# Will this change to a Trainium2 kernel pass its check?

The kernel runs 3 model parts in a row (sdxl, openelm, qwen317) on the 8 cores of one Trainium2 chip. It is written with Tile and Bass and kept as a source tree under src/, which a build step joins into one file. The check builds it, runs it in the instruction-level simulator with the race detector on, and compares the outputs with a reference. The source before the change passes.

## The change

~~~diff
--- /dev/null
+++ b/src/common/outputs.py
@@ -0,0 +1,20 @@
+from concourse import mybir
+from concourse.replica_groups import get_cc_xor_peer_info
+from src.common.exchange import ALL
+ARMS = 256
+def peer_of_arm(arm):
+    rank, node = arm.logical % 8, int(arm) // 128
+    return rank, rank and get_cc_xor_peer_info(arm.logical, rank, node_id_4=node)
+def to_rank_zero(k, dst, src):
+    with k.tc.collective(replica_groups=ALL, shared_outs=[dst[:]], sems=1, stream="outputs") as cc:
+        (recv,) = cc.sems
+        for arm in k.tc.SwitchCoreId([mybir.EngineType.Pool], n=ARMS):
+            rank, peer = peer_of_arm(arm)
+            if rank:
+                cc.remote_dma(dst[:, rank, :], src[:], remote_sem=recv, pid=peer.peer_pid, routing_id=peer.peer_routing_id,
+                              dma_engine_mask=peer.peer_dma_mask)
+            else:
+                cc.wait_entry_barrier(synchronizes=[])
+                engines = [get_cc_xor_peer_info(arm.logical + r, r, node_id_4=int(arm) // 128).peer_dma_mask.bit_count() for r in range(1, 8)]
+                cc.wait_inc(recv, sum(engines), acquire=[dst[:]])
+
--- a/src/main.py
+++ b/src/main.py
@@ -21,9 +21,9 @@
     for table in (consts.REGIONS, s_plan.REGIONS, e_plan.REGIONS, q_plan.REGIONS):
         t.place_all(table)
     stream = Stream(k, s_loads.loads(k) | e_loads.loads(k) | q_loads.loads(k))
-    stream.go("x", "qkv", "mem", "wo")
+    stream.go("x", "qkv", "mem", "wo", "wcq")
+    consts.make(k)
     setup.load(k, tables.small_loads(k))
-    consts.make(k)
     k.pool.memset(t["mixS"][:], 0.0)
     intake.run(k)
     consts.make_more(k)
@@ -31,9 +31,10 @@
     with section(k, "self") as s:
         attn.run(s, ln1.run(s))
     attn.exchange(k)
+    k.pool.memset(t["y0R"][:], 0.0)
     cross_kv.run(k)
     cross_kv.exchange(k)
-    stream.go("wcq", "wco", "gate", hold=["mixR", "ckR", "cvR"])
+    stream.go("wco", "gate", hold=["mixR", "ckR", "cvR"])
     rows.run(k)
     ffn.gather(k)
     stream.go("up", "down", "e_qkv", "e_wo", hold=["h3R"])
@@ -42,7 +43,7 @@
     hand_over.run(k)
     e_qkv.exchange(k)
     hand_over.copy_out(k)
-    stream.go("e_up", "e_down", hold=["kvR", "y0R"])
+    stream.go("e_up", "e_down", hold=["kvR"])
     e_attn.run(k)
     e_ffn.gather(k)
     stream.go("q_up", "q_down", hold=["e_hR"])
--- a/src/openelm/hand_over.py
+++ b/src/openelm/hand_over.py
@@ -1,6 +1,6 @@
-from src.common.exchange import all_gather
 from src.common.kernel import Act
 from src.common.order import section
+from src.common.outputs import to_rank_zero
 from src.openelm import qkv
 from src.openelm.rows import intake
 from src.sdxl import ffn
@@ -19,10 +19,11 @@
         s.finished(s.pool, *(t[x] for x in ("e_q5", "e_tmp", "e_tab")))
 def copy_out(k):
     t = k.t
-    all_gather(k, [(t["y0R"][:], t["y0"][:])], "outputs")
+    to_rank_zero(k, t["y0R"], t["y0"])
     out = k.outs[0].rearrange("(h r u) (c f) -> c h u r f", h=2, r=8, c=2)
     for c in range(2):
         for h in range(2):
-            p0 = 64 * c + 32 * h
-            k.act.dma_start(out=out[c, h], in_=t["y0R"][p0:p0 + 32])
+            rows = slice(64 * c + 32 * h, 64 * c + 32 * h + 32)
+            k.act.dma_start(out=out[c, h, :, 1:8], in_=t["y0R"][rows, 1:8])
+            k.act.dma_start(out=out[c, h, :, 0], in_=t["y0"][rows])
 
--- a/src/qwen317/ffn.py
+++ b/src/qwen317/ffn.py
@@ -3,6 +3,7 @@
 from src.common.exchange import ALL, all_gather, send
 from src.common.kernel import Act, Alu
 from src.common.order import section
+from src.common.outputs import to_rank_zero
 def gains(s):
     t = s.k.t
     src = t["q_hR"][:].rearrange("p r (j q n) -> p j q r n", j=4, q=3)
@@ -84,8 +85,10 @@
         s.finished(pe, t["identf"], t["resid"], t["permQ"], t["q_rsR"])
         s.finished(act, t["y2"], k.pair[1])
         s.finished(dve, t["y2"], k.pair[1])
-    send(k, [(t["y2R"][32 * q:32 * q + 16], t["y2"][32 * q:32 * q + 16], "repeat", "R p f -> S p R f", {}) for q in range(4)], [t["y2R"][:]])
+    to_rank_zero(k, t["y2R"], t["y2"])
     out = k.outs[2].rearrange("(r v) (q f) -> q v r f", r=8, q=4)
     for q in range(4):
-        (k.sp, k.act)[q % 2].dma_start(out=out[q], in_=t["y2R"][32 * q:32 * q + 16])
+        rows = slice(32 * q, 32 * q + 16)
+        (k.act, k.sp)[q % 2].dma_start(out=out[q, :, 0], in_=t["y2"][rows])
+        (k.sp, k.act)[q % 2].dma_start(out=out[q, :, 1:8], in_=t["y2R"][rows, 1:8])
 
--- a/src/qwen317/intake.py
+++ b/src/qwen317/intake.py
@@ -1,5 +1,5 @@
-from src.common.exchange import all_gather
 from src.common.order import section
+from src.common.outputs import to_rank_zero
 from src.common.quarter import pick, rms_turn
 from src.openelm import ffn
 PIECES = [(0, 0, 0, 0, 384), (0, 384, 1, 0, 128), (1, 0, 1, 128, 256), (1, 256, 2, 0, 256),
@@ -26,10 +26,11 @@
         s.finished(dve, *(t[x] for x in ("q_xn", "ste", "resid")), *k.pair[0:3])
 def copy_out(k):
     t = k.t
-    all_gather(k, [(t["y1R"][:], t["y1"][:])], "outputs")
+    to_rank_zero(k, t["y1R"], t["y1"])
     out = k.outs[1].rearrange("(h r v) (q f) -> q h v r f", h=2, r=8, q=4)
     for q in range(4):
         for h in range(2):
-            p0 = 32 * q + 16 * h
-            k.act.dma_start(out=out[q, h], in_=t["y1R"][p0:p0 + 16])
+            rows = slice(32 * q + 16 * h, 32 * q + 16 * h + 16)
+            k.act.dma_start(out=out[q, h, :, 1:8], in_=t["y1R"][rows, 1:8])
+            k.act.dma_start(out=out[q, h, :, 0], in_=t["y1"][rows])
 
--- a/src/sdxl/plan.py
+++ b/src/sdxl/plan.py
@@ -19,7 +19,7 @@
     ("cvR", 143872, [128, 8, 160], BF16, "s_ckv", "s_rows"),
     ("h3R", 146432, [128, 8, 640], BF16, "s_ag", "s_ffn"),
     ("rsR", 156672, [128, 8, 640], BF16, "s_rs", "e_in"),
-    ("y0R", 166912, [128, 8, 640], BF16, "e_kv", "q_in"),
+    ("y0R", 166912, [128, 8, 640], BF16, "s_ckv", "q_in"),
     *((f"x{j}", 156672 + 2560 * j, [128, 1280], BF16, "setup", "s_self") for j in range(4)),
     *((f"xn{j}", 166912 + 2560 * j, [128, 1280], BF16, "s_self", "s_self") for j in range(4)),
     ("junk", 146432, [128, 1280], BF16, "s_self", "s_self"),
~~~

## Review

The diff replaces two gathers on stream "outputs" and one send without a stream name by to_rank_zero, and lets the placement of y0R start at step s_ckv instead of e_kv. Which lines of src/ name y0R, y1R, y2R, the stream "outputs" or a collective, and where do they sit?

~~~text
$ grep -rnE 'y0R|y1R|y2R|"outputs"|collective\(|\bALL\b|SwitchCoreId|wait_entry_barrier|wait_inc' src
src/main.py:45:    stream.go("e_up", "e_down", hold=["kvR", "y0R"])
src/sdxl/plan.py:22:    ("y0R", 166912, [128, 8, 640], BF16, "e_kv", "q_in"),
src/qwen317/intake.py:29:    all_gather(k, [(t["y1R"][:], t["y1"][:])], "outputs")
src/qwen317/intake.py:34:            k.act.dma_start(out=out[q, h], in_=t["y1R"][p0:p0 + 16])
src/qwen317/plan.py:9:    ("y2R", 166912, [128, 8, 512], BF16, "end", "end"),
src/qwen317/ffn.py:3:from src.common.exchange import ALL, all_gather, send
src/qwen317/ffn.py:87:    send(k, [(t["y2R"][32 * q:32 * q + 16], t["y2"][32 * q:32 * q + 16], "repeat", "R p f -> S p R f", {}) for q in range(4)], [t["y2R"][:]])
src/qwen317/ffn.py:90:        (k.sp, k.act)[q % 2].dma_start(out=out[q], in_=t["y2R"][32 * q:32 * q + 16])
src/common/exchange.py:1:ALL = [list(range(8))]
src/common/exchange.py:3:    with k.tc.collective(replica_groups=ALL, shared_outs=acquire, sems=1, stream=stream) as cc:
src/common/exchange.py:8:        cc.wait_inc(recv, inc, acquire=acquire)
src/openelm/hand_over.py:22:    all_gather(k, [(t["y0R"][:], t["y0"][:])], "outputs")
src/openelm/hand_over.py:27:            k.act.dma_start(out=out[c, h], in_=t["y0R"][p0:p0 + 32])
src/openelm/plan.py:18:    ("y1R", 166912, [128, 8, 384], BF16, "q_ag", "q_sum"),
~~~

The grep showed y0R, y1R and y2R all at offset 166912 and a single collective call, at src/common/exchange.py:3, which the new to_rank_zero resembles. How does the old helper at exchange.py:1-8 arrange its sends, barrier and count, and which entry wait does it contain?

~~~text
$ cat -n src/common/exchange.py | sed -n '1,60p'
1	ALL = [list(range(8))]
2	def send(k, sends, acquire, stream=None):
3	    with k.tc.collective(replica_groups=ALL, shared_outs=acquire, sems=1, stream=stream) as cc:
4	        (recv,) = cc.sems
5	        inc = 0
6	        for dst, src, kind, pattern, sizes in sends:
7	            inc += cc.remote_dma_broadcast_einops(dst, src, remote_sem=recv, sizes=sizes or None, **{kind: pattern})
8	        cc.wait_inc(recv, inc, acquire=acquire)
9	def all_gather(k, pairs, stream=None):
10	    send(k, [(dst, src, "repeat", "R p f -> S p R f", {}) for dst, src in pairs], [dst for dst, _ in pairs], stream)
11	def scatter_sums(k, dst, tiles, parts):
12	    rows = 16 * parts
13	    sends = [(dst[rows * m:rows * m + rows].rearrange_multi_partition("(c t) r f -> c t r f", c=parts), src[:], "rearrange",
14	              "R (S t) (c f) -> S c t R f", dict(c=parts)) for m, src in enumerate(tiles)]
15	    send(k, sends, [dst[:]])
~~~

exchange.py:2-8 showed one semaphore, broadcast sends and a wait on the sum, with no entry wait written out. The new helper calls wait_entry_barrier only on rank 0. Where does lib/concourse define the entry wait, remote_dma, wait_inc, the stream argument and get_cc_xor_peer_info?

~~~text
$ grep -rnE 'entry_barrier|def remote_dma|def wait_inc|def collective|def get_cc_xor_peer_info|class SwitchCoreId|def SwitchCoreId|shared_outs' lib/concourse
(library or docs, not printed)
~~~

The search in lib/concourse placed the collective object in tile.py, with wait_inc at 727, an entry-wait helper used at 938 and 949, and the broadcast at 952. Which wait does a plain remote_dma get there, and on which engine, at tile.py 873-952?

~~~text
$ cat -n lib/concourse/tile.py | sed -n '873,952p'
(library or docs, not printed)
~~~

tile.py 873-950 showed, for a dma_start on the Pool queue, that the DMA takes the entry wait if no operation of the collective came before it in the basic block; remote_dma itself was not yet shown. Following wait_inc at tile.py:727 from the search result: do those lines show how acquire is treated?

~~~text
$ cat -n lib/concourse/tile.py | sed -n '722,801p'
(library or docs, not printed)
~~~

The new hunk ends in dma_start reads of y0R and y0 by the act queue and the diff reorders main.py. Which steps stand between the y0R zeroing after attn.exchange and its use, and which later steps follow copy_out in main.py 1-60?

~~~text
$ cat -n src/main.py | sed -n '1,60p'
1	from src.common import consts, setup
2	from src.common.kernel import Kernel
3	from src.common.order import section
4	from src.common.stream import Stream
5	from src.openelm import attn as e_attn, ffn as e_ffn, hand_over, loads as e_loads, plan as e_plan, qkv as e_qkv, tables
6	from src.qwen317 import ffn as q_ffn, intake as q_intake, loads as q_loads, plan as q_plan
7	from src.sdxl import attn, cross_kv, ffn, intake, ln1, loads as s_loads, plan as s_plan, rows
8	STEPS = ["setup", "s_self", "s_ckv", "s_mix", "s_rows", "s_ag", "s_ffn", "s_rs", "e_in", "e_kv", "e_attn", "e_ag", "e_ffn", "e_rs",
9	         "q_in", "q_ag", "q_ffn", "q_rs", "q_sum", "end"]
10	ALL8, FOUR = ("core_a", "core_b", "hbm"), ("core_a", "core_b")
11	def input_shard_spec():
12	    spec = {n: (None, FOUR) for n in ("sdxl_w_q", "sdxl_w_k", "sdxl_w_v")}
13	    for n in ("sdxl_w_ck", "sdxl_w_cv", "sdxl_w_gate", "sdxl_w_up", "openelm_w_gate", "openelm_w_up", "qwen317_w_gate", "qwen317_w_up"):
14	        spec[n] = (None, ALL8)
15	    for n in ("sdxl_w_down", "openelm_w_down", "qwen317_w_down"):
16	        spec[n] = (ALL8, None)
17	    return spec | {"sdxl_b_gate": (ALL8,), "sdxl_b_up": (ALL8,)}
18	def tile_stack_sdxl_openelm_qwen317_kernel(tc, ins, outs):
19	    k = Kernel(tc, ins, outs, STEPS)
20	    t = k.t
21	    for table in (consts.REGIONS, s_plan.REGIONS, e_plan.REGIONS, q_plan.REGIONS):
22	        t.place_all(table)
23	    stream = Stream(k, s_loads.loads(k) | e_loads.loads(k) | q_loads.loads(k))
24	    stream.go("x", "qkv", "mem", "wo")
25	    setup.load(k, tables.small_loads(k))
26	    consts.make(k)
27	    k.pool.memset(t["mixS"][:], 0.0)
28	    intake.run(k)
29	    consts.make_more(k)
30	    tables.make(k)
31	    with section(k, "self") as s:
32	        attn.run(s, ln1.run(s))
33	    attn.exchange(k)
34	    cross_kv.run(k)
35	    cross_kv.exchange(k)
36	    stream.go("wcq", "wco", "gate", hold=["mixR", "ckR", "cvR"])
37	    rows.run(k)
38	    ffn.gather(k)
39	    stream.go("up", "down", "e_qkv", "e_wo", hold=["h3R"])
40	    ffn.run(k)
41	    ffn.exchange(k)
42	    hand_over.run(k)
43	    e_qkv.exchange(k)
44	    hand_over.copy_out(k)
45	    stream.go("e_up", "e_down", hold=["kvR", "y0R"])
46	    e_attn.run(k)
47	    e_ffn.gather(k)
48	    stream.go("q_up", "q_down", hold=["e_hR"])
49	    e_ffn.run(k)
50	    e_ffn.exchange(k)
51	    q_intake.run(k)
52	    q_ffn.gather(k)
53	    q_ffn.run(k)
54	    q_ffn.exchange(k)
55	    q_intake.copy_out(k)
56	    q_ffn.finish(k)
~~~

main.py:53-56 showed q_ffn.exchange, then the y1 output, then finish with nothing named between the last two, so both output collectives now share stream "outputs" back to back, no full gather joining them. Hazards: entry counts, placement of wcq and y0R, unwritten receivers, setup order. Where does tile.py fix barrier semaphores per stream?

~~~text
$ grep -rnE 'alternate_barrier_sems|_meets_in_order|_waited_on_every_path|_key_of_signal_order|every core .*(wait|entry)|def wait_entry_barrier|def remote_dma\b|remote_dma\(' lib/concourse/tile.py
(library or docs, not printed)
~~~

The search placed remote_dma at tile.py:1108, wait_entry_barrier at 1200, and the rules for barrier sets near 2341-2417. Since both output collectives use one stream back to back, what do lines 2338-2416 require of a core that does not receive before the next collective on that stream may signal?

~~~text
$ cat -n lib/concourse/tile.py | sed -n '2338,2416p'
(library or docs, not printed)
~~~

tile.py:2363-2367 showed that a body whose transfers do not tie every core to every other needs alternate barrier sets, which to_rank_zero does not request. Placement of y0R and wcq remains open. Which src/ lines place tiles at offsets 140000-179999 or mention wcq, and for which steps?

~~~text
$ grep -rnE ', 1[4-7][0-9]{4}|wcq' src
src/main.py:36:    stream.go("wcq", "wco", "gate", hold=["mixR", "ckR", "cvR"])
src/sdxl/cross.py:9:    n = project(s, p, lambda i: t["h2T"][:, i, :], lambda i: t["s_wcq"][:, i, :], range(10))
src/sdxl/rows.py:30:        s.finished(s.pe, *(t[x] for x in ("mixR", "s_wo", "resid", "identf", "ident", "pair2", "h2T", "s_wcq", "s_wco", "ckR", "cq", "cqT", "ckT",
src/sdxl/plan.py:8:    ("s_wcq", 60160, [128, 10, 1280], BF16, "setup", "s_rows"),
src/sdxl/plan.py:18:    ("ckR", 141312, [128, 8, 160], BF16, "s_ckv", "s_rows"),
src/sdxl/plan.py:19:    ("cvR", 143872, [128, 8, 160], BF16, "s_ckv", "s_rows"),
src/sdxl/plan.py:20:    ("h3R", 146432, [128, 8, 640], BF16, "s_ag", "s_ffn"),
src/sdxl/plan.py:21:    ("rsR", 156672, [128, 8, 640], BF16, "s_rs", "e_in"),
src/sdxl/plan.py:22:    ("y0R", 166912, [128, 8, 640], BF16, "e_kv", "q_in"),
src/sdxl/plan.py:23:    *((f"x{j}", 156672 + 2560 * j, [128, 1280], BF16, "setup", "s_self") for j in range(4)),
src/sdxl/plan.py:24:    *((f"xn{j}", 166912 + 2560 * j, [128, 1280], BF16, "s_self", "s_self") for j in range(4)),
src/sdxl/plan.py:25:    ("junk", 146432, [128, 1280], BF16, "s_self", "s_self"),
src/sdxl/plan.py:28:    ("hT", 177152, [128, 10, 512], BF16, "s_self", "s_self"),
src/sdxl/plan.py:38:    ("ckvS", 146432, [128, 320], BF16, "s_ckv", "s_ckv"),
src/sdxl/plan.py:39:    ("ckT", 147456, [128, 10, 128], BF16, "s_rows", "s_rows"),
src/sdxl/plan.py:40:    ("c_xn", 150016, [128, 640], BF16, "s_rows", "s_rows"),
src/sdxl/plan.py:41:    ("h2T", 151296, [128, 10, 64], BF16, "s_rows", "s_rows"),
src/sdxl/plan.py:42:    ("cq", 152576, [128, 640], BF16, "s_rows", "s_rows"),
src/sdxl/plan.py:43:    ("cqT", 153856, [128, 10, 64], BF16, "s_rows", "s_rows"),
src/sdxl/plan.py:44:    ("cmT", 155136, [128, 10, 64], BF16, "s_rows", "s_rows"),
src/sdxl/plan.py:48:    ("f_xn", 177152, [128, 640], BF16, "s_rows", "s_rows"),
src/sdxl/plan.py:49:    ("h3S", 178432, [128, 10, 64], BF16, "s_rows", "s_ag"),
src/qwen317/plan.py:7:    ("q_hR", 152576, [128, 8, 192], BF16, "q_ag", "q_ffn"),
src/qwen317/plan.py:8:    ("q_rsR", 156672, [64, 8, 512], BF16, "q_rs", "q_sum"),
src/qwen317/plan.py:9:    ("y2R", 166912, [128, 8, 512], BF16, "end", "end"),
src/qwen317/plan.py:10:    ("q_xn", 177152, [128, 512], BF16, "q_in", "q_in"),
src/qwen317/plan.py:11:    ("q_hS", 178176, [128, 12, 16], BF16, "q_in", "q_ag"),
src/qwen317/plan.py:12:    ("q_hT", 179200, [128, 16, 128], BF16, "q_ffn", "q_ffn"),
src/openelm/plan.py:16:    ("e_hR", 146432, [128, 8, 384], BF16, "e_ag", "e_ffn"),
src/openelm/plan.py:17:    ("e_rsR", 156672, [128, 8, 384], BF16, "e_rs", "q_in"),
src/openelm/plan.py:18:    ("y1R", 166912, [128, 8, 384], BF16, "q_ag", "q_sum"),
src/openelm/plan.py:20:    ("e_xn", 177152, [128, 384], BF16, "e_in", "e_attn"),
src/openelm/plan.py:21:    ("e_hT", 178176, [128, 12, 32], BF16, "e_in", "e_in"),
src/openelm/plan.py:22:    ("e_q5", 179200, [96, 5, 64], F32, "e_in", "e_in"),
~~~

The placement table closed two questions: s_wcq at 60160 already lives from setup, and y0R, y1R and y2R lie alone at 166912 after xn in s_self. So y2R shares bytes with y1R and the longer y0R, not with q_rsR. Which actual barrier signalling, wait and check follow in tile.py 2417-2496?

~~~text
$ cat -n lib/concourse/tile.py | sed -n '2417,2496p'
(library or docs, not printed)
~~~

tile.py 2417-2496 showed the barrier set taken in turn with the option alone, and a first ready signal that is given the announced slots to wait for, the shared buffers to release and the token. q_ffn.exchange could still tie the cores if Pool ran it between the two outputs. What do the docs say on Pool order around a SwitchCoreId, block boundaries and untied bodies?

~~~text
$ grep -rnE 'SwitchCoreId|[Cc]ontrol flow|basic block|alternate_barrier|program order|tie every|earlier block|reorder' docs
(library or docs, not printed)
~~~

Those docs lines gave no ordering rule for Pool around a core switch. The adjacency seen at main.py:54-56 bears on the entry-count hazard. In src/qwen317/ffn.py, named by the diff, what does exchange send, and does finish contain any Pool work or all-core transfer ahead of the y2 output?

~~~text
$ cat -n src/qwen317/ffn.py | sed -n '30,92p'
30	        act.wait(pe, counts[a])
31	        dve.wait(act, act.did(act.eng.activation(t["q_sil"][:, a, :], k.pair[a][:, 0, 0:384], Act.Silu)))
32	        pe.wait(dve, dve.did(dve.eng.tensor_tensor(out=t["q_hn"][:, cols], in0=k.pair[a][:, 1, 0:384], in1=t["q_sil"][:, a, :], op=Alu.mult)))
33	        ps = k.pair[2][:, a, :].bitcast(BF16)[:, 0:384].rearrange("p (b n) -> p b n", b=3)
34	        for b in range(3):
35	            inst = pe.eng.transpose(ps[:, b, :], t["q_hn"][:, 384 * a + 128 * b:384 * a + 128 * b + 128], t["ident"][:, :])
36	        dve.wait(pe, pe.did(inst))
37	        done.append(dve.did(dve.eng.tensor_copy(t["q_hid"][:, 3 * a:3 * a + 3, :], ps)))
38	    products(0)
39	    products(1)
40	    hidden(0)
41	    hidden(1)
42	    return done
43	def down(s, hid):
44	    t, pe, act, dve = s.k.t, s.pe, s.act, s.dve
45	    for n in range(4):
46	        ps = s.k.pair[(3, 3, 0, 0)[n]][:, n % 2, :]
47	        for i in range(6):
48	            pe.wait(dve, hid[i // 3])
49	            inst = pe.eng.matmul(ps, t["q_hid"][:, i, :], t["q_wdn"][:, i, 512 * n:512 * n + 512], start=i == 0, stop=i == 5)
50	        c = pe.did(inst)
51	        lane, out = (dve, act)[n % 2], t[f"q_rsS{n}"]
52	        lane.wait(pe, c)
53	        s.ready(lane, lane.did(lane.eng.tensor_copy(out[:], ps) if lane is dve else lane.eng.copy(out[:], ps)), out)
54	def gather(k):
55	    t = k.t
56	    all_gather(k, [(t["q_hR"][:], t["q_hS"][:].rearrange("p a n -> p (a n)"))])
57	def run(k):
58	    t = k.t
59	    with section(k, "qwen_ffn") as s:
60	        s.act.eng.preload_act_table(Act.Silu)
61	        down(s, up(s, gains(s)))
62	        s.finished(s.pe, t["q_hT"], t["q_wg"], t["q_wu"], t["q_hn"], t["q_hid"], t["q_wdn"], t["ident"])
63	        s.finished(s.act, t["q_hR"], t["q_hT"], t["vecs1"], t["q_sil"], *k.pair)
64	        s.finished(s.dve, t["q_hR"], t["q_hT"], t["vecs1"], t["q_sil"], t["q_hn"], t["q_hid"], *k.pair)
65	def exchange(k):
66	    t = k.t
67	    rows = lambda n: t["q_rsR"][16 * n:16 * n + 16]
68	    send(k, [(rows(n), t[f"q_rsS{n}"][:], "rearrange", "R (S t) f -> S t R f", {}) for n in range(4)], [t["q_rsR"][:]])
69	def finish(k):
70	    t = k.t
71	    with section(k, "qwen_sum") as s:
72	        pe, act, dve = s.pe, s.act, s.dve
73	        p, counts = k.pair[1], []
74	        for b in range(2):
75	            pe.eng.matmul(p[:, b, 0:256], t["identf"][:, :], t["resid"][:, 256 * b:256 * b + 256], start=True, stop=False)
76	        for b in range(2):
77	            for r in range(8):
78	                inst = pe.eng.matmul(p[:, b, 0:256], t["permQ"][0:64, :], t["q_rsR"][:, r, 256 * b:256 * b + 256], start=False, stop=r == 7)
79	            counts.append(pe.did(inst))
80	        act.wait(pe, counts[0])
81	        act.did(act.eng.copy(t["y2"][:, 0:256], p[:, 0, 0:256]))
82	        dve.wait(pe, counts[1])
83	        dve.did(dve.eng.tensor_copy(t["y2"][:, 256:512], p[:, 1, 0:256]))
84	        s.finished(pe, t["identf"], t["resid"], t["permQ"], t["q_rsR"])
85	        s.finished(act, t["y2"], k.pair[1])
86	        s.finished(dve, t["y2"], k.pair[1])
87	    send(k, [(t["y2R"][32 * q:32 * q + 16], t["y2"][32 * q:32 * q + 16], "repeat", "R p f -> S p R f", {}) for q in range(4)], [t["y2R"][:]])
88	    out = k.outs[2].rearrange("(r v) (q f) -> q v r f", r=8, q=4)
89	    for q in range(4):
90	        (k.sp, k.act)[q % 2].dma_start(out=out[q], in_=t["y2R"][32 * q:32 * q + 16])
~~~

ffn.py 69-86 showed no collective inside finish: matmuls, two copies, then the y2 output at 87; the all-core exchange at 65-68 is traced before the y1 output. Pool's scheduled order, the setup and consts swap, remote_dma's own body and unwritten receivers remain unread. Which result does the check give for the changed kernel?

## Verdict

1. The change replaces the gathers of y0, y1 and the send of y2 by transfers from seven ranks to rank 0, with three bodies on stream "outputs".
2. Before, exchange.py:2-8 had every core send to and await every core, and y2 used the default stream (ffn.py:87).
3. Now ranks other than 0 receive nothing. tile.py:2363-2367 asks for alternate_barrier_sems when the transfers do not tie every core to every other; the diff does not pass it, so 2417-2421 leaves one barrier set.
4. The first ready signal (2482-2492) is given the announced slots to wait for and the shared buffer to release. y2R at 166912 overlaps y1R there, and q_rsR (156672 + 8 * 512 * 2 = 164864) ends below, so y1R and the longer y0R are the receivers that y2R shares bytes with.
5. main.py:54-56 places the all-core exchange before the y1 output, and ffn.py:69-86 has no collective between the y1 and y2 outputs. One rank can signal y2 while another still waits for y1's signals, so its wait can be met by a wrong increment. Between y0 and y1, the gathers in main.py:47-54 likely tie the cores.
6. Closed: s_wcq lives from setup (plan.py:8); the listed tiles leave y0R's bytes free after s_self.
7. Open: the setup and consts swap, the arrival count, unwritten y1R and y2R on other ranks, and Pool's scheduled order, which could put the exchange between the outputs. These weigh less.

Forecast: semaphore race.

## The check

~~~text
tile_stack_sdxl_openelm_qwen317.py: 34 modules, 1392 lines
E   concourse.bass_interp.WorkerRaceCondition: Worker process crashed during simulation: 1 (exit code 1), 2 (exit code 1), 3 (exit code 1), 4 (exit code 1), 5 (exit code 1), 6 (exit code 1), 7 (exit code 1), 8 (exit code 1)
E   Worker 1 raised bass_rust.SemaphoreRace: core 5 (I-2518) increments semaphore 254:monotonic_254 from 16 to 18 and is ordered neither after Pool (I-3626)'s wait for it >= 16 nor after core 2 (I-1666) (incremented it to 2), core 7 (I-1666) (incremented it to 4), core 0 (I-1666) (incremented it to 6), core 4 (I-1666) (incremented it to 8), core 6 (I-1666) (incremented it to 10), core 1 (I-1666) (incremented it to 12), core 5 (I-1666) (incremented it to 14), core 3 (I-1666) (incremented it to 16), which that wait counted: on hardware it may land first and be what that wait saw instead.
E   (The other workers' errors are in this exception's `raised`, and on stderr.)
1 failed
~~~

## Finding the cause

The run gave a SemaphoreRace on semaphore 254: core 5's second signal, 16 to 18, is unordered with a Pool wait for 16. The counts point at the first reuse of a barrier, likely y0 to y1. Which lines of check.log name I-3626, I-2518 and I-1666?

~~~text
$ grep -rnE 'I-3626|I-2518|I-1666|monotonic_254|src/|outputs\.py|hand_over|intake' check.log
31:bass_rust.SemaphoreRace: core 5 (I-2518) increments semaphore 254:monotonic_254 from 16 to 18 and is ordered neither after Pool (I-3626)'s wait for it >= 16 nor after core 2 (I-1666) (incremented it to 2), core 7 (I-1666) (incremented it to 4), core 0 (I-1666) (incremented it to 6), core 4 (I-1666) (incremented it t
47:bass_rust.SemaphoreRace: core 5 (I-2518) increments semaphore 254:monotonic_254 from 16 to 18 and is ordered neither after Pool (I-1677)'s wait for it >= 16 nor after core 3 (I-1666) (incremented it to 2), core 2 (I-1666) (incremented it to 4), core 7 (I-1666) (incremented it to 6), core 0 (I-1666) (incremented it t
64:bass_rust.SemaphoreRace: core 6 (I-2518) increments semaphore 254:monotonic_254 from 18 to 20 and is ordered neither after Pool (I-1672)'s wait for it >= 16 nor after core 2 (I-1666) (incremented it to 2), core 7 (I-1666) (incremented it to 4), core 0 (I-1666) (incremented it to 6), core 5 (I-1666) (incremented it t
80:bass_rust.SemaphoreRace: core 5 (I-2518) increments semaphore 254:monotonic_254 from 18 to 20 and is ordered neither after Pool (I-1669)'s wait for it >= 16 nor after core 2 (I-1666) (incremented it to 2), core 7 (I-1666) (incremented it to 4), core 0 (I-1666) (incremented it to 6), core 6 (I-1666) (incremented it t
96:bass_rust.SemaphoreRace: core 5 (I-2518) increments semaphore 254:monotonic_254 from 16 to 18 and is ordered neither after Pool (I-1675)'s wait for it >= 16 nor after core 2 (I-1666) (incremented it to 2), core 7 (I-1666) (incremented it to 4), core 0 (I-1666) (incremented it to 6), core 1 (I-1666) (incremented it t
112:bass_rust.SemaphoreRace: core 5 (I-2518) increments semaphore 254:monotonic_254 from 18 to 20 and is ordered neither after Pool (I-1676)'s wait for it >= 16 nor after core 2 (I-1666) (incremented it to 2), core 7 (I-1666) (incremented it to 4), core 0 (I-1666) (incremented it to 6), core 4 (I-1666) (incremented it 
128:bass_rust.SemaphoreRace: core 5 (I-2518) increments semaphore 254:monotonic_254 from 16 to 18 and is ordered neither after Pool (I-1671)'s wait for it >= 16 nor after core 2 (I-1666) (incremented it to 2), core 7 (I-1666) (incremented it to 4), core 0 (I-1666) (incremented it to 6), core 4 (I-1666) (incremented it 
144:bass_rust.SemaphoreRace: core 5 (I-2518) increments semaphore 254:monotonic_254 from 18 to 20 and is ordered neither after Pool (I-1670)'s wait for it >= 16 nor after core 7 (I-1666) (incremented it to 2), core 2 (I-1666) (incremented it to 4), core 0 (I-1666) (incremented it to 6), core 4 (I-1666) (incremented it 
159:E   Worker 1 raised bass_rust.SemaphoreRace: core 5 (I-2518) increments semaphore 254:monotonic_254 from 16 to 18 and is ordered neither after Pool (I-3626)'s wait for it >= 16 nor after core 2 (I-1666) (incremented it to 2), core 7 (I-1666) (incremented it to 4), core 0 (I-1666) (incremented it to 6), core 4 (I-16
~~~

Still unread is how the library keys alternate barrier sets on a named stream. The earlier search named the key function near tile.py:1857 and the mixed-use refusal at 1998. What do lines 1853-1930 say of the sets, the token and the turn for a named stream?

~~~text
$ cat -n lib/concourse/tile.py | sed -n '1853,1930p'
(library or docs, not printed)
~~~

The cure under study is the alternate barrier option in the helper. Bodies with and without it on the same groups and stream count apart (tile.py:2365-2366), so the users of the stream matter. Which lines of the changed src/ pass a stream name, open a collective or call to_rank_zero?

~~~text
$ grep -rnE 'stream=|"outputs"|to_rank_zero|collective\(|alternate_barrier' src
src/qwen317/intake.py:2:from src.common.outputs import to_rank_zero
src/qwen317/intake.py:29:    to_rank_zero(k, t["y1R"], t["y1"])
src/qwen317/ffn.py:6:from src.common.outputs import to_rank_zero
src/qwen317/ffn.py:88:    to_rank_zero(k, t["y2R"], t["y2"])
src/common/outputs.py:8:def to_rank_zero(k, dst, src):
src/common/outputs.py:9:    with k.tc.collective(replica_groups=ALL, shared_outs=[dst[:]], sems=1, stream="outputs") as cc:
src/common/exchange.py:2:def send(k, sends, acquire, stream=None):
src/common/exchange.py:3:    with k.tc.collective(replica_groups=ALL, shared_outs=acquire, sems=1, stream=stream) as cc:
src/common/exchange.py:9:def all_gather(k, pairs, stream=None):
src/openelm/hand_over.py:3:from src.common.outputs import to_rank_zero
src/openelm/hand_over.py:22:    to_rank_zero(k, t["y0R"], t["y0"])
~~~

check.log showed every listed worker failing on the same signals I-1666 and I-2518, to_rank_zero is the one user of "outputs" in that list, and alternate barriers get two sets per key. How does src/ allocate placed tiles, so that y1R's unwritten rows on other ranks may be judged?

~~~text
$ grep -rnE 'def place_all|def place|\.sbuf|alloc|add_manual_dep|def __getitem__|class .*:$|memset' src/common
src/common/arena.py:5:class Arena:
src/common/arena.py:8:        slab = nc.alloc_sbuf_tensor("arena", [128, SLAB // 4], F32)
src/common/arena.py:10:        self.pair = [nc.alloc_psum_tensor(f"pair{i}", [128, 2, 512], F32) for i in range(4)]
src/common/arena.py:11:    def place(self, name, offset, shape, dtype, first, last):
src/common/arena.py:22:        self.at[name] = self.nc.alloc_sbuf_tensor_at(name, list(shape), dtype, offset=self.base + offset)
src/common/arena.py:23:    def place_all(self, table):
src/common/arena.py:26:    def __getitem__(self, name):
src/common/banks.py:1:class Banks:
src/common/stream.py:4:class Stream:
src/common/stream.py:7:        self.sems = [k.tc.alloc_semaphore(f"stream{i}") for i in range(RING)]
src/common/order.py:2:class Lane:
src/common/order.py:17:class Section:
src/common/setup.py:15:    sem = k.tc.alloc_semaphore(name)
src/common/consts.py:28:        pool.memset(k.eps[e], e)
src/common/consts.py:29:    pool.memset(identf[:, :], 1.0)
src/common/consts.py:43:    pool.memset(t["permQ"][:, :], 0.0)
src/common/kernel.py:7:class Kernel:
src/common/kernel.py:13:        self.lanes = {n: Lane(n, e, tc.alloc_semaphore("lane_" + n)) for n, e in
~~~

Rank 0 sends nothing, so no transfer carries its entry wait. Do tile.py 1108-1180, found by the earlier search, show remote_dma taking the barrier wait in each arm?

~~~text
$ cat -n lib/concourse/tile.py | sed -n '1108,1187p'
(library or docs, not printed)
~~~

tile.py 1108-1139 showed remote_dma taking the once-per-block entry wait, and it is the one operation of a sending arm, so sending ranks wait for entry. The arena names each tile at an offset by arena.py:22. Do arena.py 1-40 order a placed tile after its forerunner and carry its bytes, which decides unwritten y1R rows?

~~~text
$ cat -n src/common/arena.py | sed -n '1,45p'
1	from concourse import mybir
2	F32, BF16 = mybir.dt.float32, mybir.dt.bfloat16
3	SLAB = 212480
4	SIZE = {F32: 4, BF16: 2}
5	class Arena:
6	    def __init__(self, nc, steps):
7	        self.nc, self.steps, self.regions, self.at = nc, steps, [], {}
8	        slab = nc.alloc_sbuf_tensor("arena", [128, SLAB // 4], F32)
9	        self.base = nc.lookup_mloc(slab).addr
10	        self.pair = [nc.alloc_psum_tensor(f"pair{i}", [128, 2, 512], F32) for i in range(4)]
11	    def place(self, name, offset, shape, dtype, first, last):
12	        size = SIZE[dtype]
13	        for n in shape[1:]:
14	            size *= n
15	        a, b = self.steps.index(first), self.steps.index(last)
16	        assert a <= b and name not in self.at, f"{name}: {first} comes after {last}, or a name used twice"
17	        assert offset % 32 == 0 and offset + size <= SLAB, f"{name}: [{offset}, {offset + size}) does not fit"
18	        for other, lo, hi, c, d in self.regions:
19	            clash = offset < hi and lo < offset + size and a <= d and c <= b
20	            assert not clash, f"{name} and {other} share bytes while both are live"
21	        self.regions.append((name, offset, offset + size, a, b))
22	        self.at[name] = self.nc.alloc_sbuf_tensor_at(name, list(shape), dtype, offset=self.base + offset)
23	    def place_all(self, table):
24	        for row in table:
25	            self.place(*row)
26	    def __getitem__(self, name):
27	        return self.at[name]
~~~

The alternate cure rests on the rank 0 arm also waiting for entry before the next signal on the stream. Do tile.py 1200-1240, which hold wait_entry_barrier, show that its wait executes on Pool under the collective's token?

~~~text
$ cat -n lib/concourse/tile.py | sed -n '1200,1240p'
(library or docs, not printed)
~~~

tile.py 1200-1209 showed wait_entry_barrier waiting on Pool under the token, so each arm waits for entry. arena.py names tiles at offsets with no clearing; unwritten y1R and y2R rows stay open. Does giving the outputs stream two barrier sets in turn cure the race reported by check.log?

check.log shows semaphore 254, an entry barrier, raised by eight signals I-1666 in steps of 2 to 16, then by core 5's I-2518 from 16 to 18. That second signal is ordered neither after worker 1's Pool wait I-3626 for 16 nor after the first signals. Those are the first two bodies on stream "outputs", likely y0 and y1. outputs.py:9 takes one barrier set, and each sending rank receives nothing, so a fast rank that has passed its own wait may signal the next body while another still waits. The old all-to-all transfer in exchange.py:2-8 tied every core to every other. The change set this off by putting to_rank_zero on that stream without alternate_barrier_sems, which tile.py:2363-2367 asks for.

~~~diff
--- a/src/common/outputs.py
+++ b/src/common/outputs.py
@@ -6,7 +6,7 @@
     rank, node = arm.logical % 8, int(arm) // 128
     return rank, rank and get_cc_xor_peer_info(arm.logical, rank, node_id_4=node)
 def to_rank_zero(k, dst, src):
-    with k.tc.collective(replica_groups=ALL, shared_outs=[dst[:]], sems=1, stream="outputs") as cc:
+    with k.tc.collective(replica_groups=ALL, shared_outs=[dst[:]], sems=1, stream="outputs", alternate_barrier_sems=True) as cc:
         (recv,) = cc.sems
         for arm in k.tc.SwitchCoreId([mybir.EngineType.Pool], n=ARMS):
             rank, peer = peer_of_arm(arm)
~~~

The kernel likely passes: y0 and y2 use one set and y1 the other, and a rank signals y2 after its y1 wait, which needs every rank's y1 signal and so every y0 wait. A bad read of unwritten y1R or y2R rows on the sending ranks is the remaining risk.

~~~text
tile_stack_sdxl_openelm_qwen317.py: 34 modules, 1392 lines
E   concourse.bass_interp.WorkerFailure: Worker process crashed during simulation: 2 (exit code 1), 3 (exit code 1), 4 (exit code 1), 5 (exit code 1), 6 (exit code 1), 7 (exit code 1), 8 (exit code 1)
E   Worker 2 raised RuntimeError: Attempt to read data for sbuf tensor timed_kernel/y1R_185 (id: 91) accessed memory that's potentially conflicting with
E     - timed_kernel/y0R_129 (debug: Some(OpDebugInfo(OpDebugInfoData { op_name: None, tensorizer_id: None, filename: Some("tile_stack_sdxl_openelm_qwen317.py"), lineno: Some(25), bass_funcname: Some("common_arena__Arena.place"), kernel_name: Some("test_tile_stack_sdxl_openelm_qwen317:timed_kernel"), 
E    [len(self.mem_ids) = 128]
E   caused by RuntimeError: in instruction I-2810: OpDebugInfo(OpDebugInfoData { op_name: None, tensorizer_id: None, filename: Some("tile_stack_sdxl_openelm_qwen317.py"), lineno: Some(853), bass_funcname: Some("qwen317_intake__copy_out"), kernel_name: Some("test_tile_stack_sdxl_openelm_qwen317:timed_kernel"), 
E   (The other workers' errors are in this exception's `raised`, and on stderr.)
1 failed
~~~

The two barrier sets removed the semaphore race from the message; workers 2 to 8 now crash, and worker 2's error names qwen317 copy_out, reading y1R where y0R wrote the bytes last. y2R is placed at the same offset and gets the same treatment. Do zero fills of y1R and y2R ahead of their collectives cure that?

The message names I-2810 in copy_out of src/qwen317/intake.py reading y1R on worker 2, with bytes last written through y0R. In outputs.py the remote transfer fills rows of rank 0 alone, while the out copies in intake.py read y1R[rows, 1:8] on each rank. On the sending ranks nothing writes y1R, and the change zeroes y0R only, in main.py. arena.py:22 gives y1R, y0R and y2R separate tensors at offset 166912, so the y0R fill does not count as a write through y1R. The former all_gather wrote y1R on each core. finish in src/qwen317/ffn.py reads y2R[rows, 1:8] in the same way. The change set it off by replacing the gather in copy_out with to_rank_zero.

~~~diff
--- a/src/main.py
+++ b/src/main.py
@@ -51,8 +51,10 @@
     e_ffn.exchange(k)
     q_intake.run(k)
     q_ffn.gather(k)
+    k.pool.memset(t["y1R"][:], 0.0)
     q_ffn.run(k)
     q_ffn.exchange(k)
     q_intake.copy_out(k)
+    k.pool.memset(t["y2R"][:], 0.0)
     q_ffn.finish(k)
 
~~~

The kernel likely passes: each rank now writes y1R and y2R through their own tensors before the ready signal releases them, and rank 0's y1R and y2R are then overwritten at 1:8 by the peers. An order problem between a fill and the earlier tile's output copy is the remaining risk.

~~~text
tile_stack_sdxl_openelm_qwen317.py: 34 modules, 1394 lines
Relative error of output 0 in the simulator: 5.079e-03
Relative error of output 1 in the simulator: 6.381e-03
Relative error of output 2 in the simulator: 7.505e-03
1 passed
~~~

The fix was run again with one part left out at a time (lines of the changed kernel):
- src/common/outputs.py:9: needed; without it: E   concourse.bass_interp.WorkerRaceCondition: Worker process crashed during simulation: 1 (exit code 1), 2 (exit code 1), 3 (exit code 1), 4 (exit code 1), 5 (exit code 1), 6 (exit code 1), 7 (exit c
- src/main.py:54: needed; without it: E   concourse.bass_interp.WorkerFailure: Worker process crashed during simulation: 2 (exit code 1), 3 (exit code 1), 4 (exit code 1), 5 (exit code 1), 6 (exit code 1), 7 (exit code 1), 8 (exit code 1)
- src/main.py:57: needed; without it: E   concourse.bass_interp.WorkerFailure: Worker process crashed during simulation: 2 (exit code 1), 3 (exit code 1), 4 (exit code 1), 5 (exit code 1), 6 (exit code 1), 7 (exit code 1), 8 (exit code 1)

## Why

In outputs.py seven ranks send to rank 0 and await no arrivals there, so with one barrier set a rank could signal the next body while another still waited. Core 5's I-2518 raised semaphore 254 from 16 to 18, ordered neither after worker 1's Pool wait for 16 nor after the eight first signals. These counts fit the first reuse, likely y0 to y1, not y1 to y2 as in the verdict; the messages name no bodies. Leaving out outputs.py:9 brought WorkerRaceCondition back.

The first try slipped in weighing unwritten y1R and y2R less: worker 2 failed reading y1R, its bytes last written through y0R.

In these runs one barrier set held with all-to-all outputs and failed with sends to rank 0 alone, which held with two sets and each receiver zeroed through its own tensor.

Read before the verdict: src/common/exchange.py:1-60, lib/concourse/tile.py:873-952, lib/concourse/tile.py:722-801, src/main.py:1-60, lib/concourse/tile.py:2338-2416, lib/concourse/tile.py:2417-2496, src/qwen317/ffn.py:30-92.
